# Will this change to a Trainium2 kernel pass its check?

The kernel runs 3 model parts in a row (whispe, codegen350, persimmon) on the 8 cores of one Trainium2 chip. It is written with Tile and Bass and kept as a source tree under src/, which a build step joins into one file. The check builds it, runs it in the instruction-level simulator with the race detector on, and compares the outputs with a reference. The source before the change passes.

## The change

~~~diff
--- a/src/codegen350/down.py
+++ b/src/codegen350/down.py
@@ -23,11 +23,11 @@
         (self.kit.nc.scalar.copy if n else self.kit.nc.vector.tensor_copy)(out, self.ps[t, n][:])
     def send(self):
         self.channel.swap(self.kit.live.got[self.j][:], self.part[:], "R (S p) t c -> S (R p) t c")
-    def ops(self, rank, patience, needs):
+    def ops(self, rank, patience, needs, behind):
         out, puts = [], []
         for t in range(2):
             for n in range(WIDTH // COLS):
-                mm = Op(PE, pe(*[COLS] * (HT + 1)), lambda t=t, n=n: self.matmuls(t, n), list(needs), rank, patience, POOLS[n])
+                mm = Op(PE, pe(*[COLS] * (HT + 1)), lambda t=t, n=n: self.matmuls(t, n), list(needs), rank, patience, POOLS[n], behind=behind)
                 puts.append(Op(ACT if n else DVE, act(COLS) if n else dve(COLS), lambda t=t, n=n: self.put(t, n), [mm], rank, frees=[mm]))
                 out.append(mm)
         self.sent = Op(NET, net(1.0), self.send, list(puts), rank)
--- a/src/codegen350/flow.py
+++ b/src/codegen350/flow.py
@@ -11,7 +11,7 @@
 from src.persimmon import enter as enter3
 from src.persimmon.merge import Merge
 from src.whispe import finish as finish1
-WEIGHTS = 25.0
+WEIGHTS = 23.5
 def run(kit):
     kit.arena.stage("codegen350.run")
     with Channel(kit, finish1.buffers(kit) + buffers(kit) + enter3.buffers(kit), 4) as channel:
@@ -29,18 +29,18 @@
     span = lambda j: (j * BLOCK, BLOCK)
     keys, first = qkv.Turned(kit, attend.SHAPE, qkv.K, 0, TOKENS), qkv.Turned(kit, attend.SHAPE, qkv.Q, *span(FIRST))
     last, values = qkv.Turned(kit, attend.SHAPE, qkv.Q, *span(LAST)), qkv.Values(kit, attend.SHAPE, qkv.V, 0, TOKENS)
-    out += [gate] + keys.ops(0, turn.puts) + first.ops(1, turn.puts) + values.ops(4, turn.puts) + last.ops(20, turn.puts)
+    out += [gate] + keys.ops(0, turn.puts) + first.ops(1, turn.puts) + values.ops(4, turn.puts) + last.ops(20, turn.puts, 0.3)
     one, zero = attend.block(kit, FIRST), attend.block(kit, LAST)
     ups = [Up(kit, FIRST), Up(kit, LAST)]
     downs = [Down(kit, j, channel) for j in (FIRST, LAST)]
     enter = enter3.Enter(kit, channel)
     out += one.ops(2, [values.last], keys.puts + first.puts)
     out += ups[0].ops(9, 0.0, None, one.exps, turn.puts)
-    out += downs[0].ops(11, 0.0, ups[0].gelus + [one.last])
+    out += downs[0].ops(11, 0.0, ups[0].gelus[:1], ups[0].gelus + [one.last])
     out += enter.ops(12, downs[0].sent)
     out += zero.ops(20, [values.last], keys.puts + last.puts, ups[0].gelus)
     out += ups[1].ops(24, 0.1, ups[0], zero.exps, ())
-    out += downs[1].ops(26, 0.1, ups[1].gelus + [zero.last])
+    out += downs[1].ops(26, 0.1, ups[1].gelus + [zero.last], [])
     out.append(Op(SP, 0.0, lambda: kit.stream.pump(4, gate=live.gate3), enter.totals))
     out += Merge(kit).ops(18, WEIGHTS, [enter.sent])
     return out
--- a/src/codegen350/qkv.py
+++ b/src/codegen350/qkv.py
@@ -3,6 +3,7 @@
 from src.common.planner import ACT, DVE, PE, Op, act, dve, pe
 from src.common.softmax import ROWS
 Q, K, V = range(3)
+PER = 2
 class Projection:
     def __init__(self, kit, shape, i, first, n):
         self.kit, self.shape, self.i, self.n = kit, shape, i, n
@@ -10,13 +11,18 @@
     def weight(self, k):
         at = (self.i * KT + k) * P
         return self.kit.stream.get("codegen350.qkvo")[:, at : at + P]
-    def matmuls(self):
-        self.ps = self.kit.ps("codegen350.scores", self.shape.scores, (P, self.n))
-        for k in range(KT):
+    def matmuls(self, part):
+        if part == 0:
+            self.ps = self.kit.ps("codegen350.scores", self.shape.scores, (P, self.n))
+        for k in range(part * PER, (part + 1) * PER):
             rhs = self.kit.live.h[:, k, self.span]
             self.kit.nc.tensor.matmul(self.ps[:], lhsT=self.weight(k), rhs=rhs, start=k == 0, stop=k == KT - 1)
-    def op(self, rank, needs):
-        return Op(PE, pe(*[self.n] * KT), self.matmuls, list(needs), rank, pool="scores")
+    def parts(self, rank, needs, patience):
+        out = []
+        for part in range(KT // PER):
+            after = out[-1:] + needs[part * PER : (part + 1) * PER]
+            out.append(Op(PE, pe(*[self.n] * PER), lambda part=part: self.matmuls(part), after, rank, patience, None if part else "scores"))
+        return out
 class Turned(Projection):
     def angles(self):
         kit = self.kit
@@ -32,24 +38,26 @@
         (lo, hi), live = ROWS[h], self.kit.live
         out = (live.q if self.i == Q else live.k)[h][lo:hi, self.span]
         (self.kit.nc.vector.tensor_copy if h else self.kit.nc.scalar.copy)(out, self.out[lo:hi, :])
-    def ops(self, rank, needs):
-        mm = self.op(rank, needs)
-        by = Op(DVE, dve(self.n, 2), self.angles, [mm], rank, frees=[mm])
+    def ops(self, rank, needs, patience=0.0):
+        mm = self.parts(rank, needs, patience)
+        by = Op(DVE, dve(self.n, 2), self.angles, mm[-1:], rank, frees=mm[:1])
         add = Op(PE, pe(self.n, self.n), self.add, [by], rank, pool="keys")
         self.puts = [Op(DVE if h else ACT, dve(self.n) if h else act(self.n), lambda h=h: self.put(h), [add], rank, frees=[add]) for h in range(2)]
-        return [mm, by, add] + self.puts
+        return [*mm, by, add] + self.puts
 class Values(Projection):
-    def matmuls(self):
-        self.ps = self.kit.ps("codegen350.scores", self.shape.scores, (P, TILES, 2, HEAD))
-        for t in range(TILES):
-            for k in range(KT):
-                lhs = self.kit.live.h[:, k, t * P : (t + 1) * P]
-                self.kit.nc.tensor.matmul(self.ps[:, t], lhsT=lhs, rhs=self.weight(k), start=k == 0, stop=k == KT - 1)
+    def matmuls(self, t):
+        if t == 0:
+            self.ps = self.kit.ps("codegen350.scores", self.shape.scores, (P, TILES, 2, HEAD))
+        for k in range(KT):
+            lhs = self.kit.live.h[:, k, t * P : (t + 1) * P]
+            self.kit.nc.tensor.matmul(self.ps[:, t], lhsT=lhs, rhs=self.weight(k), start=k == 0, stop=k == KT - 1)
     def put(self):
         out, src = self.kit.live.v[:].rearrange("p t h e -> p (t h) e"), self.ps[:].rearrange("p t h e -> p (t h) e")
         self.kit.nc.vector.tensor_copy(out[:, :, :HEAD], src)
     def ops(self, rank, needs):
-        mm = Op(PE, pe(*[P] * (KT * TILES)), self.matmuls, list(needs), rank, pool="scores")
-        self.last = Op(DVE, dve(TOKENS), self.put, [mm], rank, frees=[mm])
-        return [mm, self.last]
+        mm = []
+        for t in range(TILES):
+            mm.append(Op(PE, pe(*[P] * KT), lambda t=t: self.matmuls(t), mm[-1:] + list(needs), rank, 0.0, None if t else "scores"))
+        self.last = Op(DVE, dve(TOKENS), self.put, mm[-1:], rank, frees=mm[:1])
+        return mm + [self.last]
 
--- a/src/common/norms.py
+++ b/src/common/norms.py
@@ -7,9 +7,13 @@
         self.raw, self.mv = kit.sb(name + ".raw"), kit.sb(name + ".mv")
         self.mean, self.var, self.eps, self.neg, self.rstd, self.shift = (self.mv[lo:hi, i : i + 1] for i in range(6))
     def stats(self, parts):
+        for c, part in enumerate(parts):
+            self.part(c, part)
+        self.whole()
+    def part(self, c, x):
+        self.kit.nc.vector.bn_stats(self.raw[self.lo : self.hi, c, :], x)
+    def whole(self):
         nc, rows = self.kit.nc, slice(self.lo, self.hi)
-        for c, part in enumerate(parts):
-            nc.vector.bn_stats(self.raw[rows, c, :], part)
         nc.vector.bn_aggr(self.mv[rows, 0:2], self.raw[rows])
         nc.vector.tensor_scalar(self.eps, self.var, EPS, None, ALU.add)
     def total(self, x, junk):
--- a/src/common/planner.py
+++ b/src/common/planner.py
@@ -22,16 +22,17 @@
     pool: str = None
     frees: list = field(default_factory=list)
     ready: float = 0.0
+    behind: list = field(default_factory=list)
 def order(ops, pools):
-    end, busy, takes, freed_by = {}, defaultdict(float), defaultdict(list), {}
+    end, begun, busy, takes, freed_by = {}, {}, defaultdict(float), defaultdict(list), {}
     for op in ops:
         for taker in op.frees:
             freed_by[taker] = op
     left, out = list(ops), []
     def start(op):
-        if any(a not in end for a in op.after):
+        if any(a not in end for a in op.after + op.behind):
             return None
-        at = max([busy[op.engine], op.ready] + [end[a] + (HOP if a.engine != op.engine else 0.0) for a in op.after])
+        at = max([busy[op.engine], op.ready] + [begun[a] + 0.01 for a in op.behind] + [end[a] + (HOP if a.engine != op.engine else 0.0) for a in op.after])
         if op.pool and len(takes[op.pool]) >= pools[op.pool]:
             last = freed_by[takes[op.pool][-pools[op.pool]]]
             if last not in end:
@@ -43,7 +44,8 @@
         assert starts, "the stage's work waits for itself"
         _, _, at, i = min(starts)
         op = left.pop(i)
-        end[op] = busy[op.engine] = at + op.cost
+        begun[op], end[op] = at, at + op.cost
+        busy[op.engine] = end[op]
         if op.pool:
             takes[op.pool].append(op)
         out.append((at, op))
--- a/src/persimmon/enter.py
+++ b/src/persimmon/enter.py
@@ -25,13 +25,14 @@
         norm, n = self.norm, self.n
         self.kit.live.sum = {}
         totals = self.totals = [Op(PE, pe(*[COLS] * 3), lambda i=i: finish2.run(self.kit, FIRST, i, RINGS[i]), [got], rank, pool=POOLS[i]) for i in range(2)]
-        stats = Op(DVE, 1.5, lambda: norm.stats([self.part(0), self.part(1)]), totals, rank)
-        root = Op(POOL, 0.75, norm.root, [stats], rank)
+        stats = [Op(DVE, 0.65, lambda i=i: norm.part(i, self.part(i)), [totals[i]], rank) for i in range(2)]
+        stats.append(Op(DVE, 0.35, norm.whole, list(stats), rank))
+        root = Op(POOL, 0.75, norm.root, stats[-1:], rank)
         centers = [Op(DVE, dve(COLS), lambda: norm.center(n[LO:HI, :COLS], self.part(0)), [root], rank)]
         centers.append(Op(ACT, act(COLS), lambda: norm.center_act(n[LO:HI, COLS:], self.part(1)), [root], rank))
         self.sent = Op(NET, net(0.5), self.send, centers, rank)
         keeps = [Op(DVE if i else ACT, dve(COLS) if i else act(COLS), lambda i=i: finish2.keep(self.kit, FIRST, i), centers, rank + 1, frees=[totals[i]]) for i in range(2)]
-        return [*totals, stats, root, *centers, self.sent, *keeps, Op(POOL, 1.1, self.double, keeps, rank + 5)]
+        return [*totals, *stats, root, *centers, self.sent, *keeps, Op(POOL, 1.1, self.double, keeps, rank + 5)]
 def turn(kit):
     nc, live = kit.nc, kit.live
     live.ng = kit.sb("persimmon.h")
--- a/src/persimmon/merge.py
+++ b/src/persimmon/merge.py
@@ -28,8 +28,8 @@
     def ops(self, rank, ready, needs):
         out, tens = [], []
         for k in range(KT):
-            a = Op(ACT, act(HIDDEN), lambda k=k: self.scale(k), [], rank, 0.3, ready=ready + k)
-            out += [a, Op(DVE, 1.35, lambda k=k: self.add(k), [a], rank, 0.3)]
+            a = Op(ACT, act(HIDDEN), lambda k=k: self.scale(k), [], rank, 0.4, ready=ready + k)
+            out += [a, Op(DVE, 1.35, lambda k=k: self.add(k), [a], rank, 0.4)]
         for m in range(HT):
             tens.append(Op(PE, 0.45, lambda m=m: self.products(m), list(needs) + tens[-1:], rank, 0.3, ready=ready + KT))
         return out + tens + [Op(DVE, 0.15, self.bias, list(tens), rank)]
--- a/src/whispe/begin.py
+++ b/src/whispe/begin.py
@@ -26,10 +26,10 @@
     for j in range(BLOCKS):
         block = norm_a.Block(kit, j)
         ops += block.ops(ops[:1])
-        q, k, v = qkv.block(kit, j, block.puts)
-        ops += q + k + v
-        queries.append(q[1:])
-        keys += k[1:]
+        mine, q, k, v = qkv.block(kit, j, block.puts)
+        ops += mine
+        queries.append(q)
+        keys += k
         values += v
         roots = block.roots
     ones = Op(POOL, 1.6, lambda: softmax.ones(kit, kit.nc.gpsimd.memset), list(roots), 25)
--- a/src/whispe/qkv.py
+++ b/src/whispe/qkv.py
@@ -3,18 +3,20 @@
 from src.common.softmax import ROWS
 from src.whispe.attend import SHAPE
 Q, K, V = range(3)
+ORDER = ((0, 4, 1, 5), (2, 6, 3, 7))
 class Projection:
     def __init__(self, kit, i, at, n):
         self.kit, self.i, self.span = kit, i, slice(at, at + n)
         self.t = at // P
-    def matmuls(self):
+    def matmuls(self, parts):
         nc, h, w = self.kit.nc, self.kit.live.h, self.kit.stream.get("whispe.qkv")
         n = self.span.stop - self.span.start
-        self.ps = self.kit.ps("whispe.scores", SHAPE.scores, (P, 2, HEAD) if self.i == V else (P, n))
-        for k in range(KT):
+        if 0 in parts:
+            self.ps = self.kit.ps("whispe.scores", SHAPE.scores, (P, 2, HEAD) if self.i == V else (P, n))
+        for k in (k for part in parts for k in ORDER[part]):
             weight, tokens = w[:, (self.i * KT + k) * P : (self.i * KT + k + 1) * P], h[:, k, self.span]
             lhs, rhs = (tokens, weight) if self.i == V else (weight, tokens)
-            nc.tensor.matmul(self.ps[:], lhsT=lhs, rhs=rhs, start=k == 0, stop=k == KT - 1)
+            nc.tensor.matmul(self.ps[:], lhsT=lhs, rhs=rhs, start=k == ORDER[0][0], stop=k == ORDER[1][-1])
     def put(self, h):
         nc, live, (lo, hi) = self.kit.nc, self.kit.live, ROWS[h]
         dst, bias = (live.q, "whispe_b_q") if self.i == Q else (live.k, "whispe_b_k")
@@ -28,12 +30,17 @@
         self.kit.nc.vector.tensor_tensor(self.kit.live.v[:, self.t, :, :HEAD], self.ps[:], bias, ALU.add)
     def ops(self, needs, rank):
         n = self.span.stop - self.span.start
-        mm = Op(PE, pe(*[n] * KT), self.matmuls, needs, rank, pool="scores")
         if self.i == V:
-            return [mm, Op(DVE, dve(P), self.put_values, [mm], rank, frees=[mm])]
-        return [mm] + [Op(DVE if h else ACT, dve(n) if h else act(n), lambda h=h: self.put(h), [mm], rank, frees=[mm]) for h in range(2)]
+            mm = Op(PE, pe(*[n] * KT), lambda: self.matmuls((0, 1)), needs, rank, pool="scores")
+            self.puts = [Op(DVE, dve(P), self.put_values, [mm], rank, frees=[mm])]
+            return [mm] + self.puts
+        a = Op(PE, pe(*[n] * (KT // 2)), lambda: self.matmuls((0,)), [needs[k] for k in ORDER[0]], rank, pool="scores")
+        b = Op(PE, pe(*[n] * (KT // 2)), lambda: self.matmuls((1,)), [a] + [needs[k] for k in ORDER[1]], rank)
+        self.puts = [Op(DVE if h else ACT, dve(n) if h else act(n), lambda h=h: self.put(h), [b], rank, frees=[a]) for h in range(2)]
+        return [a, b] + self.puts
 def block(kit, j, needs):
-    q, k = (Projection(kit, i, j * BLOCK, BLOCK).ops(needs, 2 * j + 2) for i in (Q, K))
-    v = [op for t in range(BLOCK // P) for op in Projection(kit, V, j * BLOCK + t * P, P).ops(needs, 11)]
-    return q, k, v
+    parts = [Projection(kit, i, j * BLOCK, BLOCK) for i in (Q, K)]
+    parts += [Projection(kit, V, j * BLOCK + t * P, P) for t in range(BLOCK // P)]
+    ops = [op for p in parts for op in p.ops(needs, 11 if p.i == V else 2 * j + 2)]
+    return ops, parts[0].puts, parts[1].puts, [op for p in parts[2:] for op in p.puts]
 
~~~

## Review

The diff gives Op a field behind and lets Down.ops start its matmuls after only ups[0].gelus[:1], with the other gelus merely begun. What do the matmuls in src/codegen350/down.py read, in what order, and which pools do they take?

~~~text
$ cat -n src/codegen350/down.py | sed -n '1,50p'
1	from src.codegen350.attend import POOLS, RINGS
2	from src.codegen350.config import BLOCKS, HT
3	from src.common.dims import COLS, KT, P, WIDTH
4	from src.common.planner import ACT, DVE, NET, PE, Op, act, dve, net, pe
5	def buffers(kit):
6	    kit.live.got = [kit.sb("codegen350.got") for _ in range(BLOCKS)]
7	    return [t[:] for t in kit.live.got]
8	class Down:
9	    def __init__(self, kit, j, channel):
10	        self.kit, self.j, self.channel, self.ps = kit, j, channel, {}
11	        self.part = kit.sb("codegen350.part")
12	    def matmuls(self, t, n):
13	        kit, live = self.kit, self.kit.live
14	        w_o = kit.stream.get("codegen350.qkvo")[:, 3 * KT * P : 4 * KT * P]
15	        down = kit.stream.get("codegen350.down").rearrange("p (k c) -> p k c", c=WIDTH)
16	        rows, cols = slice(t * P, (t + 1) * P), slice(n * COLS, (n + 1) * COLS)
17	        ps = self.ps[t, n] = kit.ps(*RINGS[n], (P, COLS))
18	        for m in range(HT):
19	            kit.nc.tensor.matmul(ps[:], lhsT=live.hid[:, m, self.j, rows], rhs=down[:, m, cols], start=m == 0, stop=False)
20	        kit.nc.tensor.matmul(ps[:], lhsT=live.mix[:, self.j, rows], rhs=w_o[:, cols], start=False, stop=True)
21	    def put(self, t, n):
22	        out = self.part[:, t, n * COLS : (n + 1) * COLS]
23	        (self.kit.nc.scalar.copy if n else self.kit.nc.vector.tensor_copy)(out, self.ps[t, n][:])
24	    def send(self):
25	        self.channel.swap(self.kit.live.got[self.j][:], self.part[:], "R (S p) t c -> S (R p) t c")
26	    def ops(self, rank, patience, needs):
27	        out, puts = [], []
28	        for t in range(2):
29	            for n in range(WIDTH // COLS):
30	                mm = Op(PE, pe(*[COLS] * (HT + 1)), lambda t=t, n=n: self.matmuls(t, n), list(needs), rank, patience, POOLS[n])
31	                puts.append(Op(ACT if n else DVE, act(COLS) if n else dve(COLS), lambda t=t, n=n: self.put(t, n), [mm], rank, frees=[mm]))
32	                out.append(mm)
33	        self.sent = Op(NET, net(1.0), self.send, list(puts), rank)
34	        return out + puts + [self.sent]
~~~

The diff also changes order in src/common/planner.py so that an operation may start once each of its behind entries has begun. How does that file choose, sort and emit the operations, and what happens with ties and pools?

~~~text
$ cat -n src/common/planner.py | sed -n '1,75p'
1	from collections import defaultdict
2	from dataclasses import dataclass, field
3	PE, ACT, DVE, POOL, SP, NET = "PE", "ACT", "DVE", "POOL", "SP", "NET"
4	HOP = 0.08
5	TABLE = 1.3
6	def pe(*columns):
7	    return sum(n / 1950 + 0.01 for n in columns)
8	def act(n, count=1):
9	    return count * (0.2 + n * 0.00083)
10	def dve(n, count=1):
11	    return count * (0.08 + n * 0.00104)
12	def net(megabytes):
13	    return 3.5 + 3 * megabytes
14	@dataclass(eq=False)
15	class Op:
16	    engine: str
17	    cost: float
18	    emit: object
19	    after: list = field(default_factory=list)
20	    rank: float = 0.0
21	    patience: float = 0.0
22	    pool: str = None
23	    frees: list = field(default_factory=list)
24	    ready: float = 0.0
25	def order(ops, pools):
26	    end, busy, takes, freed_by = {}, defaultdict(float), defaultdict(list), {}
27	    for op in ops:
28	        for taker in op.frees:
29	            freed_by[taker] = op
30	    left, out = list(ops), []
31	    def start(op):
32	        if any(a not in end for a in op.after):
33	            return None
34	        at = max([busy[op.engine], op.ready] + [end[a] + (HOP if a.engine != op.engine else 0.0) for a in op.after])
35	        if op.pool and len(takes[op.pool]) >= pools[op.pool]:
36	            last = freed_by[takes[op.pool][-pools[op.pool]]]
37	            if last not in end:
38	                return None
39	            at = max(at, end[last] + HOP)
40	        return at
41	    while left:
42	        starts = [(at + op.patience, op.rank, at, i) for i, op in enumerate(left) if (at := start(op)) is not None]
43	        assert starts, "the stage's work waits for itself"
44	        _, _, at, i = min(starts)
45	        op = left.pop(i)
46	        end[op] = busy[op.engine] = at + op.cost
47	        if op.pool:
48	            takes[op.pool].append(op)
49	        out.append((at, op))
50	    out.sort(key=lambda x: x[0])
51	    return out, max(end.values())
52	def emit(ops, pools):
53	    ordered, length = order(ops, pools)
54	    for _, op in ordered:
55	        op.emit()
56	    print("PLAN", len(ops), round(length, 1), [round(at, 1) for at, op in ordered if op.engine == NET])
57	    return length
~~~

down.py lines 14 to 20 read live.hid for each m and live.mix last, and planner.py line 50 sorts emission by planned start time. Open hazards: a PSUM bank shared by interleaved groups, a part reading h before its writer, a ring slot blocking PE, and earlier Merge weights. From line 1 of down.py: what are POOLS, RINGS and SHAPE in src/codegen350/attend.py?

~~~text
$ cat -n src/codegen350/attend.py | sed -n '1,40p'
1	from src.codegen350.config import SCALE, TOKENS
2	from src.common import heads
3	SHAPE = heads.Shape("codegen350", TOKENS, True, SCALE, scores=(0, 1), keys=(2, 3), mixed=4, row=5)
4	RINGS = (("codegen350.scores", SHAPE.scores), ("codegen350.keys", SHAPE.keys))
5	POOLS = ("scores", "keys")
6	def block(kit, j):
7	    def put(j, turned):
8	        kit.nc.scalar.copy(kit.live.mix[:, j, :], turned[:].rearrange("p t q -> p (t q)"))
9	    return heads.Block(kit, SHAPE, j, put=put)
~~~

down.py did not show who writes live.hid. Following the ups[0].gelus argument in the flow.py hunk: on which engine does src/codegen350/up.py write live.hid, in which order are gelus listed, and do its matmuls hold pool slots?

~~~text
$ cat -n src/codegen350/up.py | sed -n '1,45p'
1	from src.codegen350.config import HIDDEN, HT
2	from src.common.dims import ACTF, BLOCK, KT, P
3	from src.common.planner import ACT, PE, TABLE, Op, act, pe
4	BANKS = (6, 7)
5	class Up:
6	    def __init__(self, kit, j):
7	        self.kit, self.j, self.ps = kit, j, {}
8	    def matmuls(self, m, part):
9	        kit, b = self.kit, m // 2
10	        w = kit.stream.get("codegen350.up").rearrange("p (k c) -> p k c", c=HIDDEN)
11	        if m % 2 == part == 0:
12	            self.ps[b] = kit.ps("codegen350.up", [BANKS[b]], (P, 2, BLOCK))
13	        for k in range(part * KT // 2, (part + 1) * KT // 2):
14	            rhs = kit.live.h[:, k, self.j * BLOCK : (self.j + 1) * BLOCK]
15	            kit.nc.tensor.matmul(self.ps[b][:, m % 2, :], lhsT=w[:, k, m * P : (m + 1) * P], rhs=rhs, start=k == 0, stop=k == KT - 1)
16	    def gelu(self, m):
17	        out, bias = self.kit.live.hid[:, m, self.j, :], self.kit.vecs.col("codegen350_b_up", m)
18	        self.kit.nc.scalar.activation(out, self.ps[m // 2][:, m % 2, :], ACTF.Gelu_apprx_tanh, bias=bias)
19	    def ops(self, rank, patience, before, exps, needs):
20	        out, self.gelus = [], []
21	        for m in range(HT):
22	            for part in range(2):
23	                after = out[-1:] + list(needs) + (before.gelus[m // 2 * 2 : m // 2 * 2 + 2] if before else [])
24	                out.append(Op(PE, pe(*[BLOCK] * (KT // 2)), lambda m=m, part=part: self.matmuls(m, part), after, rank, patience))
25	        for m, mm in enumerate(out[1::2]):
26	            cost = act(BLOCK) + (TABLE if exps and m == 0 else 0.0)
27	            self.gelus.append(Op(ACT, cost, lambda m=m: self.gelu(m), [mm] + list(exps) + self.gelus[-1:], rank + 1))
28	        return out + self.gelus
~~~

The flow.py hunk passes turn.puts, sliced per part in Projection.parts, as a wait for each pair of k, beside the part before it and, for part 0, a slot of the scores pool. What else does src/codegen350/flow.py put in the same stage, where is turn made, and which pools does emit get?

~~~text
$ cat -n src/codegen350/flow.py | sed -n '1,60p'
1	from src.codegen350 import attend, qkv
2	from src.codegen350.down import Down, buffers
3	from src.codegen350.config import TOKENS
4	from src.codegen350.enter import Turn
5	from src.codegen350.flow_dims import FIRST, LAST
6	from src.codegen350.up import Up
7	from src.common import planner
8	from src.common.dims import BLOCK
9	from src.common.exchange import Channel
10	from src.common.planner import SP, Op
11	from src.persimmon import enter as enter3
12	from src.persimmon.merge import Merge
13	from src.whispe import finish as finish1
14	WEIGHTS = 25.0
15	def run(kit):
16	    kit.arena.stage("codegen350.run")
17	    with Channel(kit, finish1.buffers(kit) + buffers(kit) + enter3.buffers(kit), 4) as channel:
18	        planner.emit(ops(kit, channel), {**attend.SHAPE.pools()})
19	def ops(kit, channel):
20	    live = kit.live
21	    live.hid, live.mix = kit.sb("codegen350.hid"), kit.sb("codegen350.mix")
22	    turn = Turn(kit)
23	    out = turn.ops(0)
24	    def behind():
25	        kit.stream.pump(4, gate=live.gate2)
26	        finish1.send(kit, channel, live.gate2)
27	        finish1.store(kit)
28	    gate = Op(SP, 0.0, behind, out[:1])
29	    span = lambda j: (j * BLOCK, BLOCK)
30	    keys, first = qkv.Turned(kit, attend.SHAPE, qkv.K, 0, TOKENS), qkv.Turned(kit, attend.SHAPE, qkv.Q, *span(FIRST))
31	    last, values = qkv.Turned(kit, attend.SHAPE, qkv.Q, *span(LAST)), qkv.Values(kit, attend.SHAPE, qkv.V, 0, TOKENS)
32	    out += [gate] + keys.ops(0, turn.puts) + first.ops(1, turn.puts) + values.ops(4, turn.puts) + last.ops(20, turn.puts)
33	    one, zero = attend.block(kit, FIRST), attend.block(kit, LAST)
34	    ups = [Up(kit, FIRST), Up(kit, LAST)]
35	    downs = [Down(kit, j, channel) for j in (FIRST, LAST)]
36	    enter = enter3.Enter(kit, channel)
37	    out += one.ops(2, [values.last], keys.puts + first.puts)
38	    out += ups[0].ops(9, 0.0, None, one.exps, turn.puts)
39	    out += downs[0].ops(11, 0.0, ups[0].gelus + [one.last])
40	    out += enter.ops(12, downs[0].sent)
41	    out += zero.ops(20, [values.last], keys.puts + last.puts, ups[0].gelus)
42	    out += ups[1].ops(24, 0.1, ups[0], zero.exps, ())
43	    out += downs[1].ops(26, 0.1, ups[1].gelus + [zero.last])
44	    out.append(Op(SP, 0.0, lambda: kit.stream.pump(4, gate=live.gate3), enter.totals))
45	    out += Merge(kit).ops(18, WEIGHTS, [enter.sent])
46	    return out
~~~

gelus run in m order on ACT, each after its own matmuls, and Up uses banks 6 and 7, apart from (0, 1) and (2, 3) of attend.py line 3; whether one slot fills a bank is still open. flow.py line 22 makes Turn from src/codegen350/enter.py. From the diff's needs[...] indexing: which lines build each puts list, and which k does each entry cover?

~~~text
$ grep -rnE 'puts\b|def (put|turn|double|ps|get|pump)\(|class (Turn|Block|Shape)|live\.h = |def pools|live\.h\[|BLOCK, |^KT|KT = |KT, ' src
src/common/flip.py:1:from src.common.dims import ACTF, ALU, BF16, KT, P
src/common/kit.py:12:    def ps(self, name, banks, shape, **kw):
src/common/dims.py:9:KT = WIDTH // P
src/common/vecs.py:19:    def turn(self, bank):
src/common/stream.py:28:    def pump(self, count, gate=None):
src/common/stream.py:45:    def get(self, name):
src/common/heads.py:2:from src.common.dims import ALU, BF16, BLOCK, COLS, HEAD, P
src/common/heads.py:8:class Shape:
src/common/heads.py:24:    def pools(self):
src/common/heads.py:90:        keys = [Op(PE, pe(BLOCK, BLOCK), lambda p=p: self.keys(p), [copy], rank, pool="keys") for p in range(self.pairs)]
src/common/heads.py:93:class Block:
src/common/heads.py:105:    def turn(self):
src/whispe/config.py:1:from src.common.dims import AXES, BLOCK, KT, OWN, P
src/whispe/norm_a.py:1:from src.common.dims import ACTF, ALU, BF16, BLOCK, KT, P, WIDTH
src/whispe/norm_a.py:14:    kit.live.h = kit.sb("whispe.h")
src/whispe/norm_a.py:40:class Block:
src/whispe/norm_a.py:48:    def put(self, k):
src/whispe/norm_a.py:49:        nc, out = self.kit.nc, self.kit.live.h[:, k, self.j * BLOCK : (self.j + 1) * BLOCK]
src/whispe/norm_a.py:59:        self.puts = [Op(DVE if k // 4 else ACT, dve(BLOCK) if k // 4 else act(BLOCK), lambda k=k: self.put(k), flips + needs, PER * self.j + 1) for k in range(KT)]
src/whispe/norm_a.py:60:        return out + self.puts
src/whispe/plan.py:2:from src.common.dims import BF16, BLOCK, CORES, F32, KT, P, WIDTH
src/whispe/plan.py:12:    Buf("whispe.h", (P, KT, TOKENS), BF16, BEGIN, BEGIN),
src/whispe/plan.py:22:    Buf("whispe.mix", (P, KT, ROWS), BF16, OUT, OUT),
src/whispe/plan.py:29:    Buf("whispe.h2", (P, KT, ROWS), BF16, OUT, FFN),
src/whispe/begin.py:29:        q, k, v = qkv.block(kit, j, block.puts)
src/whispe/ffn.py:1:from src.common.dims import ACTF, COLS, KT, P, WIDTH
src/whispe/out_proj.py:2:from src.common.dims import ALU, COLS, HALF, KT, OWN, P, WIDTH
src/whispe/qkv.py:1:from src.common.dims import ACTF, ALU, BLOCK, HEAD, KT, P
src/whispe/qkv.py:18:    def put(self, h):
src/whispe/qkv.py:36:    q, k = (Projection(kit, i, j * BLOCK, BLOCK).ops(needs, 2 * j + 2) for i in (Q, K))
src/persimmon/merge.py:1:from src.common.dims import ACTF, ALU, KT, P
src/persimmon/plan.py:2:from src.common.dims import BF16, BLOCK, COLS, CORES, F32, KT, OWN, P, WIDTH
src/persimmon/plan.py:9:    Buf("persimmon.w", (P, KT, HIDDEN), BF16, BEFORE, UP),
src/persimmon/plan.py:15:    Buf("persimmon.h", (P, KT, BLOCK), BF16, UP, UP),
src/persimmon/enter.py:4:from src.common.dims import BF16, BLOCK, COLS, KT, OWN, P, WIDTH
src/persimmon/enter.py:21:    def double(self):
src/persimmon/enter.py:35:def turn(kit):
src/persimmon/up.py:1:from src.common.dims import ACTF, ALU, BLOCK, KT, P
src/codegen350/down.py:3:from src.common.dims import COLS, KT, P, WIDTH
src/codegen350/down.py:21:    def put(self, t, n):
(70 lines in all)
~~~

norm_a.py lines 49 and 59 build entry k of block.puts for h[:, k] of one block, so the ORDER indexing in whispe/qkv.py fits; the capped list did not reach codegen350/enter.py. flow.py line 22 leads there: does turn.puts hold one entry per k, in order and over all tokens, as qkv.py's slice of needs assumes?

~~~text
$ cat -n src/codegen350/enter.py | sed -n '1,70p'
1	from src.codegen350.attend import POOLS, RINGS
2	from src.codegen350.config import ROWS, TILES, TOKENS
3	from src.common.dims import ACTF, ALU, BF16, COLS, HALF, KT, P
4	from src.common.norms import Norm
5	from src.common.planner import ACT, DVE, PE, Op, act, dve, pe
6	from src.whispe import finish as finish1
7	PAIRS = KT // 2
8	def buffers(kit):
9	    kit.live.rows2 = kit.sb("codegen350.all")
10	    return [kit.live.rows2[:]]
11	def run(kit, channel):
12	    live = kit.live
13	    parts = [ps[:ROWS, :] for ps in live.down]
14	    norm, n = Norm(kit, "codegen350.ln", 0, ROWS), kit.sb("codegen350.n")
15	    norm.stats(parts)
16	    norm.root()
17	    norm.center(n[:, :COLS], parts[0])
18	    norm.center_act(n[:, COLS:], parts[1])
19	    channel.gather(live.rows2[:], n[:], "R (b i) c -> S (R i) b c", i=HALF)
20	    finish1.run(kit)
21	class Turn:
22	    def __init__(self, kit):
23	        self.kit, self.ps = kit, {}
24	        self.h = kit.live.h = kit.sb("codegen350.h")
25	    def flip(self, b):
26	        kit = self.kit
27	        self.ps[b] = kit.ps(*RINGS[b % 2], (P, 2, TOKENS), dtype=BF16)
28	        for k in (2 * b, 2 * b + 1):
29	            for t in range(TILES):
30	                mm = kit.nc.tensor.transpose(self.ps[b][:, k % 2, t * P : (t + 1) * P], kit.live.rows2[:, t, k * P : (k + 1) * P], kit.consts.eye)
31	                if k == t == 0:
32	                    kit.live.gate2 = mm
33	    def put(self, k):
34	        nc, src, vec = self.kit.nc, self.ps[k // 2][:, k % 2, :], self.kit.vecs
35	        g, b = vec.col("codegen350_g_a", k), vec.col("codegen350_b_a", k)
36	        if k % 2:
37	            nc.scalar.activation(self.h[:, k, :], src, ACTF.Identity, bias=b, scale=g)
38	        else:
39	            nc.vector.tensor_scalar(self.h[:, k, :], src, g, b, ALU.mult, ALU.add)
40	    def ops(self, rank):
41	        out, self.puts = [], []
42	        for b in range(PAIRS):
43	            flip = Op(PE, pe(*[P] * (2 * TILES)), lambda b=b: self.flip(b), [], rank, pool=POOLS[b % 2])
44	            out.append(flip)
45	            for k in (2 * b, 2 * b + 1):
46	                cost = act(TOKENS) if k % 2 else dve(TOKENS)
47	                self.puts.append(Op(ACT if k % 2 else DVE, cost, lambda k=k: self.put(k), [flip], rank, frees=[flip]))
48	        return out + self.puts
~~~

Still open is how a PSUM slot is given and reclaimed, since parts of one accumulation now let other PE work between them. From line 12 of kit.py in the grep: how does kit.ps give a slot?

~~~text
$ cat -n src/common/kit.py | sed -n '1,45p'
1	from types import SimpleNamespace
2	from src.common.arena import Arena
3	from src.common.stream import Stream
4	class Kit:
5	    def __init__(self, tc, ins, outs, bufs, stages, loads):
6	        self.tc, self.nc, self.ins, self.outs = tc, tc.nc, ins, outs
7	        self.arena = Arena(tc, bufs, stages)
8	        self.stream = Stream(self, loads)
9	        self.live = SimpleNamespace()
10	    def sb(self, name):
11	        return self.arena.take(name)
12	    def ps(self, name, banks, shape, **kw):
13	        return self.arena.turn_of(name, banks, shape, **kw)
~~~

attend.py line 9 hands one block to heads.Block, whose last operation stands in the new behind list. From line 93 of heads.py in the grep: which operations take the scores and keys banks there?

~~~text
$ cat -n src/common/heads.py | sed -n '1,80p'
1	from dataclasses import dataclass
2	from src.common.dims import ALU, BF16, BLOCK, COLS, HEAD, P
3	from src.common.planner import ACT, DVE, NET, PE, TABLE, Op, act, dve, pe
4	from src.common.softmax import EXTRA, divide, exp, max_to_row, row_max
5	PITCH = HEAD + 2
6	STEPS = BLOCK // P
7	@dataclass(frozen=True)
8	class Shape:
9	    name: str
10	    tokens: int
11	    causal: bool
12	    scale: float
13	    scores: tuple
14	    keys: tuple
15	    mixed: int
16	    row: int
17	    def seen(self, t):
18	        return (t + 1) * P if self.causal else self.tokens
19	    def chunks(self, j):
20	        n = [self.seen(STEPS * j + i) for i in range(STEPS)]
21	        out = [[(i, 0, min(COLS, n[i]))] for i in range(STEPS)]
22	        rest = [(i, COLS, n[i] - COLS) for i in range(STEPS) if n[i] > COLS]
23	        return out + ([rest] if rest else [])
24	    def pools(self):
25	        return {"scores": len(self.scores), "keys": len(self.keys), "row": 1, "mixed": 1}
26	class Unit:
27	    def __init__(self, kit, a, j, h):
28	        self.kit, self.a, self.j, self.h = kit, a, j, h
29	        self.neg, self.ps, self.tiles = kit.sb(a.name + ".neg"), {}, {}
30	        self.chunks = a.chunks(j)
31	        split = len(self.chunks) > STEPS
32	        self.part = [kit.sb(a.name + ".max") for _ in range(2)] if split else [self.neg]
33	        self.pairs = a.seen(STEPS * j + 1) // (2 * P)
34	    def score(self, c):
35	        kit, a, nc, live = self.kit, self.a, self.kit.nc, self.kit.live
36	        ps = self.ps[c] = kit.ps(a.name + ".scores", a.scores, (P, COLS))
37	        for at, (i, first, n) in enumerate(self.chunks[c]):
38	            t = STEPS * self.j + i
39	            out, lhs = ps[:, at * n : (at + 1) * n], live.q[self.h][:, t * P : (t + 1) * P]
40	            nc.tensor.matmul(out, lhsT=lhs, rhs=live.k[self.h][:, first : first + n], start=True, stop=not a.causal, skip_group_check=True)
41	            if a.causal:
42	                nc.tensor.matmul(out[:, n - P :], lhsT=kit.consts.eye, rhs=kit.consts.mask, start=False, stop=True, skip_group_check=True)
43	    def max(self, c):
44	        i, _, n = self.chunks[c][0]
45	        m = len(self.chunks[c])
46	        row_max(self.kit, self.part[c // STEPS][:, i : i + m], self.ps[c][:, : m * n].rearrange("p (m n) -> p m n", m=m))
47	    def combine(self):
48	        self.kit.nc.vector.tensor_tensor(self.neg[:], self.part[0][:], self.part[1][:], ALU.min)
49	    def row(self):
50	        at = EXTRA[self.h]
51	        self.ps["row"] = self.kit.ps(self.a.name + ".row", [self.a.row], (P, BLOCK))
52	        for i in range(STEPS):
53	            max_to_row(self.kit, self.ps["row"][at : at + 1, i * P : (i + 1) * P], self.neg[:, i : i + 1], self.kit.consts.eye)
54	    def copy(self):
55	        at, j = EXTRA[self.h], self.j
56	        self.kit.nc.scalar.copy(self.kit.live.q[self.h][at : at + 1, j * BLOCK : (j + 1) * BLOCK], self.ps["row"][at : at + 1, :])
57	    def keys(self, pair):
58	        kit, a, j, nc, live = self.kit, self.a, self.j, self.kit.nc, self.kit.live
59	        ps = self.ps["keys", pair] = kit.ps(a.name + ".keys", a.keys, (P, 2, BLOCK))
60	        edge = a.causal and pair == j
61	        for i in range(2):
62	            t, c = 2 * pair + i, i * P if edge else 0
63	            rhs = live.q[self.h][:, j * BLOCK + c : (j + 1) * BLOCK]
64	            nc.tensor.matmul(ps[:, i, c:], lhsT=live.k[self.h][:, t * P : (t + 1) * P], rhs=rhs, start=True, stop=not edge, skip_group_check=True)
65	            if edge:
66	                nc.tensor.matmul(ps[:, i, c : c + P], lhsT=kit.consts.mask, rhs=kit.consts.eye, start=False, stop=True, skip_group_check=True)
67	    def exp(self, pair):
68	        kit, a, ps = self.kit, self.a, self.ps["keys", pair]
69	        p = self.tiles[pair] = kit.sb(a.name + ".p")
70	        if a.causal and pair == self.j:
71	            for i in range(2):
72	                exp(kit, p[:, i, i * P :], ps[:, i, i * P :], a.scale)
73	        else:
74	            exp(kit, p[:], ps[:], a.scale)
75	    def sums(self, block):
76	        a, h = self.a, self.h
77	        for i in range(STEPS):
78	            n = a.seen(STEPS * self.j + i) // P
79	            for t in range(n):
80	                lhs, rhs = self.tiles[t // 2][:, t % 2, i * P : (i + 1) * P], self.kit.live.v[:, t, h, : HEAD + 1]
~~~

codegen350/enter.py lines 42 to 47 list puts by k over all tokens, so Projection.parts slices them rightly; heads.py line 36 takes scores banks in the same ring, and its last was not in those lines. kit.py line 13 leads to Arena: does turn_of give one bank per slot?

~~~text
$ cat -n src/common/arena.py | sed -n '1,80p'
1	from dataclasses import dataclass
2	from math import prod
3	from src.common.dims import BANK, BF16, F32
4	LIMIT = 207 * 1024
5	@dataclass(frozen=True)
6	class Buf:
7	    name: str
8	    shape: tuple
9	    dtype: object
10	    first: str
11	    last: str
12	    count: int = 1
13	    @property
14	    def bytes(self):
15	        size = prod(self.shape[1:]) * (2 if self.dtype is BF16 else 4)
16	        return -(-size // 32) * 32
17	def plan(bufs, stages):
18	    at = {s: i for i, s in enumerate(stages)}
19	    slots = [(b, i) for b in bufs for i in range(b.count)]
20	    slots.sort(key=lambda x: (-(at[x[0].last] - at[x[0].first] + 1) * x[0].bytes, x[0].name, x[1]))
21	    placed, out = [], {}
22	    for b, i in slots:
23	        lo, hi = at[b.first], at[b.last]
24	        assert lo <= hi, b
25	        taken = sorted((o, o + n) for o, n, l, h in placed if l <= hi and lo <= h)
26	        off = 0
27	        for s, e in taken:
28	            if off + b.bytes <= s:
29	                break
30	            off = max(off, e)
31	        placed.append((off, b.bytes, lo, hi))
32	        out[b.name, i] = off
33	    top = max(o + n for o, n, _, _ in placed)
34	    assert top <= LIMIT, f"the plan needs {top} bytes per partition"
35	    return out
36	class Arena:
37	    def __init__(self, tc, bufs, stages):
38	        self.bufs = {b.name: b for b in bufs}
39	        assert len(self.bufs) == len(bufs)
40	        self.offsets = plan(bufs, stages)
41	        self.at = {s: i for i, s in enumerate(stages)}
42	        self.now = 0
43	        self.turn = {}
44	        self.tc = tc
45	    def open(self, stack):
46	        self.sbuf = stack.enter_context(self.tc.sbuf_pool(name="arena", bufs=1))
47	        self.psum = stack.enter_context(self.tc.psum_pool(name="banks", bufs=1))
48	        return self
49	    def stage(self, name):
50	        assert self.at[name] >= self.now
51	        self.now = self.at[name]
52	    def take(self, name):
53	        b = self.bufs[name]
54	        assert self.at[b.first] <= self.now <= self.at[b.last], f"{name} is not planned for stage {self.now}"
55	        n = self.turn[name] = self.turn.get(name, -1) + 1
56	        return self.sbuf.tile(list(b.shape), b.dtype, name=f"{name}_{n}".replace(".", "_"), offset=self.offsets[name, n % b.count])
57	    def bank(self, name, index, shape, dtype=F32):
58	        n = self.turn[name] = self.turn.get(name, -1) + 1
59	        return self.psum.tile(list(shape), dtype, name=f"{name}_{n}".replace(".", "_"), offset=index * BANK)
60	    def turn_of(self, name, banks, shape, dtype=F32):
61	        n = self.turn.get(name, -1) + 1
62	        return self.bank(name, banks[n % len(banks)], shape, dtype)
~~~

Earlier Merge work is open: the flow.py hunk lowers WEIGHTS, the ready time of Merge's ACT operations, while flow.py pumps loads at gate2 and gate3. From lines 28 and 45 of stream.py in the grep: can get be emitted ahead of the pump of its load?

~~~text
$ cat -n src/common/stream.py | sed -n '1,65p'
1	from dataclasses import dataclass
2	from src.common.arena import Buf
3	from src.common.dims import BF16, P
4	from src.common.order import wait_for
5	SLOT = 4096
6	SLOTS = 16
7	SEMS = 12
8	TICKS = 16
9	@dataclass
10	class Load:
11	    name: str
12	    last: str
13	    views: list
14	def bufs(loads, first):
15	    return [Buf(f"ring{s}", (P, SLOT), BF16, first, loads[s::SLOTS][-1].last) for s in range(SLOTS)]
16	class Stream:
17	    def __init__(self, kit, loads):
18	        self.kit, self.slots, self.loads, self.next, self.ring = kit, {}, loads, 0, 0
19	        self.sems = [kit.tc.alloc_semaphore(f"stream{i}") for i in range(SEMS)]
20	    def fetch(self, tile, pairs, queue, gate=None):
21	        sem = self.sems[self.ring % SEMS]
22	        self.ring += 1
23	        with self.kit.tc.tile_critical(name="fetch", done={(sem, TICKS * len(pairs)): [tile[:]]}) as section:
24	            for out, view in pairs:
25	                queue.dma_start(out=out, in_=view).then_inc(sem, TICKS)
26	        if gate is not None:
27	            wait_for(self.kit, section, gate, "the exchange has the DMA engines")
28	    def pump(self, count, gate=None):
29	        for load in self.loads[self.next : self.next + count]:
30	            slot, at, pairs = self.kit.arena.take(f"ring{self.next % SLOTS}"), 0, []
31	            for view in load.views:
32	                n = 1
33	                for x in view.shape[1:]:
34	                    n *= x
35	                dst = slot[:, at : at + n]
36	                if len(view.shape) == 3:
37	                    dst = dst.rearrange("p (a b) -> p a b", a=view.shape[1])
38	                pairs.append((dst, view))
39	                at += n
40	            assert at <= SLOT, load.name
41	            self.fetch(slot, pairs, self.kit.nc.sync, gate)
42	            gate = None
43	            self.slots[load.name] = slot
44	            self.next += 1
45	    def get(self, name):
46	        return self.slots[name]
~~~

arena.py line 59 places each PSUM tile at index * BANK; line 56 reuses bytes by count. stream.py lines 43 and 46 make get fail before its pump, and line 30 reuses slot next % SLOTS. Which loads are pumped and read where, and what do heads.py's exps and last wait for?

~~~text
$ grep -rnE 'stream\.(get|pump)|Load\(|lambda p=p:|self\.(exps|last) =|self\.copy,|self\.sums|self\.turn,|self\.put,' src
src/common/heads.py:89:        copy = Op(ACT, act(BLOCK), self.copy, [row], rank, frees=[row])
src/common/heads.py:90:        keys = [Op(PE, pe(BLOCK, BLOCK), lambda p=p: self.keys(p), [copy], rank, pool="keys") for p in range(self.pairs)]
src/common/heads.py:91:        ex = [Op(ACT, act(2 * BLOCK), lambda p=p: self.exp(p), [keys[p]], rank, frees=[keys[p]]) for p in range(self.pairs)]
src/common/heads.py:111:        self.exps = []
src/common/heads.py:125:            self.last = Op(NET, 0.0, lambda: self.send(self.j, self.rows), [div], rank + 1)
src/common/heads.py:127:        turn = Op(PE, pe(P, P), self.turn, [div], rank + 1, pool="keys")
src/common/heads.py:128:        self.last = Op(ACT, act(BLOCK), lambda: self.put(self.j, self.turned), [turn], rank + 1, frees=[turn])
src/whispe/config.py:15:    out = [Load("whispe.qkv", "whispe.begin", [k_tiles("w_q"), k_tiles("w_k"), k_tiles("w_v")])]
src/whispe/config.py:17:    out += [Load(f"whispe.o{h}", "whispe.out", [w_o[:, h * KT // 2 : (h + 1) * KT // 2, :]]) for h in range(2)]
src/whispe/config.py:21:        out.append(Load(f"whispe.up{c}", "whispe.ffn", [up[:, :, c * CHUNK : (c + 1) * CHUNK]]))
src/whispe/config.py:22:        out.append(Load(f"whispe.down{c}", "whispe.ffn", [down[:, c * per : (c + 1) * per, :]]))
src/whispe/flow.py:22:    kit.stream.pump(9)
src/whispe/flow.py:30:        kit.stream.pump(3)
src/whispe/begin.py:12:    kit.stream.pump(1)
src/whispe/begin.py:15:    kit.stream.pump(2)
src/whispe/begin.py:19:    kit.stream.pump(2)
src/whispe/begin.py:21:    kit.stream.pump(AHEAD - 4)
src/whispe/ffn.py:8:    w = kit.stream.get(f"whispe.up{c}").rearrange("p (k c) -> p k c", c=CHUNK)
src/whispe/ffn.py:18:    w = kit.stream.get(f"whispe.down{c}").rearrange("p (k c) -> p k c", c=WIDTH)
src/whispe/out_proj.py:35:            w = kit.stream.get(f"whispe.o{k // (KT // 2)}").rearrange("p (k c) -> p k c", c=WIDTH)
src/whispe/qkv.py:11:        nc, h, w = self.kit.nc, self.kit.live.h, self.kit.stream.get("whispe.qkv")
src/persimmon/down.py:7:    w = kit.stream.get(f"persimmon.down{n}").rearrange("p (k c) -> p k c", c=COLS)
src/persimmon/config.py:13:    out = [Load(f"persimmon.up{u}", "codegen350.run", [up[:, h + PAIR * u : h + PAIR * (u + 1), :] for h in (0, half)]) for u in range(half // PAIR)]
src/persimmon/config.py:14:    return out + [Load(f"persimmon.down{n}", "persimmon.down", [down[:, :, n * COLS : (n + 1) * COLS]]) for n in range(IN // COLS)]
src/persimmon/merge.py:7:    slot = kit.stream.get(f"persimmon.up{k // PAIR}").rearrange("p (k c) -> p k c", c=HIDDEN)
src/codegen350/down.py:14:        w_o = kit.stream.get("codegen350.qkvo")[:, 3 * KT * P : 4 * KT * P]
src/codegen350/down.py:15:        down = kit.stream.get("codegen350.down").rearrange("p (k c) -> p k c", c=WIDTH)
src/codegen350/config.py:16:        Load("codegen350.qkvo", "codegen350.run", [k_tiles("w_q"), k_tiles("w_k"), k_tiles("w_v"), k_tiles("w_o")]),
src/codegen350/config.py:17:        Load("codegen350.up", "codegen350.run", [k_tiles("w_up")]),
src/codegen350/config.py:18:        Load("codegen350.down", "codegen350.run", [k_tiles("w_down")]),
src/codegen350/flow.py:25:        kit.stream.pump(4, gate=live.gate2)
src/codegen350/flow.py:44:    out.append(Op(SP, 0.0, lambda: kit.stream.pump(4, gate=live.gate3), enter.totals))
src/codegen350/up.py:10:        w = kit.stream.get("codegen350.up").rearrange("p (k c) -> p k c", c=HIDDEN)
src/codegen350/qkv.py:12:        return self.kit.stream.get("codegen350.qkvo")[:, at : at + P]
src/codegen350/qkv.py:53:        self.last = Op(DVE, dve(TOKENS), self.put, [mm], rank, frees=[mm])
~~~

heads.py lines 127 and 128 show the block's last operation is an ACT copy after a PE turn; line 91 ties each exp to its keys. The loads are named, but slot numbers, sizes and the Merge's pump were not shown. Is the early Down start closed by emission order, and does anything left open outweigh it in the check?

## Verdict

1. The change splits projections into parts, starts Down's matmuls once ups[0].gelus[0] has ended and the other gelus and one.last have begun, splits statistics and moves Merge earlier. 2. Before, Down waited for all of ups[0].gelus and one.last to end. Now planner.order places it at least 0.01 after each has begun, and line 50 sorts emission by start. Each writer of live.hid (up.py 16-18) and live.mix (attend.py 8) is therefore emitted ahead of its reader (down.py 18-20), and Tile likely adds the wait. 3. Deadlock: each gelu follows its own PE matmuls (up.py 25-27), and one.last follows its PE turn (heads.py 127-128), so these stand ahead of Down on PE. 4. Parts: Turn.puts (codegen350/enter.py 40-47) and block.puts (norm_a.py 59) are indexed by k, so each part waits for what it reads. ORDER begins at k 0 and ends at 7, matching start and stop. 5. Banks: arena.py 59-62 gives each ring slot its own bank. Part 0 takes the slot and the diff's frees name part 0. 6. Open: a slot with two readers counts as freed by the later listed one (planner.py 27-29), so the next taker could be planned ahead of a delayed ACT reader; the order of exchanges on NET; the pump of Merge's weights before 23.5, where stream.get would fail. No printed line shows any of these firing. The early Down start weighs most and comes out ordered, so the kernel likely passes.

Forecast: passes.

## The check

~~~text
tile_stack_whispe_codegen350_persimmon.py: 45 modules, 1539 lines
Relative error of output 0 in the simulator: 3.339e-03
Relative error of output 1 in the simulator: 4.811e-03
Relative error of output 2 in the simulator: 5.610e-03
1 passed
~~~

## What the pass rests on

The result shows the changed kernel passing with output errors of 3.339e-03, 4.811e-03 and 5.610e-03, so the early Down start failed nowhere in the check. The hazards left open did not fire in it. The flow.py hunk holds the behind list of downs[0]. Does the kernel fail when that list alone is emptied?

The behind list of downs[0] keeps its matmuls, in emission order, after the writers of two of the tiles they read: each gelu of ups[0] that writes live.hid and the ACT copy that writes live.mix. With the list emptied, gelus[0] alone is awaited, and the planner likely places a Down matmul on PE 0.08 after it, ahead of gelus 2 and 3 or of one.last. The matmul should then read parts of live.hid or live.mix that are not written yet, a bad read.

~~~diff
--- a/src/codegen350/flow.py
+++ b/src/codegen350/flow.py
@@ -36,7 +36,7 @@
     enter = enter3.Enter(kit, channel)
     out += one.ops(2, [values.last], keys.puts + first.puts)
     out += ups[0].ops(9, 0.0, None, one.exps, turn.puts)
-    out += downs[0].ops(11, 0.0, ups[0].gelus[:1], ups[0].gelus + [one.last])
+    out += downs[0].ops(11, 0.0, ups[0].gelus[:1], [])
     out += enter.ops(12, downs[0].sent)
     out += zero.ops(20, [values.last], keys.puts + last.puts, ups[0].gelus)
     out += ups[1].ops(24, 0.1, ups[0], zero.exps, ())
~~~

The build likely goes through, and the simulator stops with a bad read at a matmul of src/codegen350/down.py, lines 19 or 20, on bytes of codegen350.hid or codegen350.mix that are uninitialized or another tensor's.

~~~text
tile_stack_whispe_codegen350_persimmon.py: 45 modules, 1539 lines
E   concourse.bass_interp.WorkerFailure: Worker process crashed during simulation: 1 (exit code 1), 2 (exit code 1), 3 (exit code 1), 4 (exit code 1), 5 (exit code 1), 6 (exit code 1), 7 (exit code 1), 8 (exit code 1)
E   Worker 1 raised RuntimeError: Attempt to read data for sbuf tensor codegen350_hid_0_1475 (id: 152) accessed memory that's potentially conflicting with
E     - whispe_n_4_294 (debug: Some(OpDebugInfo(OpDebugInfoData { op_name: None, tensorizer_id: None, filename: Some("tile_stack_whispe_codegen350_persimmon.py"), lineno: Some(78), bass_funcname: Some("common_arena__Arena.take"), kernel_name: Some("test_tile_stack_whispe_codegen350_persimmon:timed_kernel"), 
E    [len(self.mem_ids) = 216]
E   caused by RuntimeError: in instruction I-3854: OpDebugInfo(OpDebugInfoData { op_name: None, tensorizer_id: None, filename: Some("tile_stack_whispe_codegen350_persimmon.py"), lineno: Some(422), bass_funcname: Some("codegen350_down__Down.matmuls"), kernel_name: Some("test_tile_stack_whispe_codegen350_persimmon:timed_kernel"), 
E   (The other workers' errors are in this exception's `raised`, and on stderr.)
1 failed
~~~

## Why

In src/codegen350/flow.py the changed downs[0] is planned to start after the end of ups[0].gelus[0] and, through behind, at least 0.01 after every gelu of ups[0] and one.last have begun. src/common/planner.py sorts operations by planned start before emitting them, so these writers of live.hid and live.mix are emitted before the matmuls of downs[0] that read them. The full change passed. With the behind list alone emptied, worker 1 failed in Down.matmuls: its read of codegen350_hid_0_1475 met bytes potentially conflicting with whispe_n_4_294. The runs do not isolate which gelu was missing, whether one.last and live.mix needed the list, or what the change's other parts contribute. In these runs, downs[0] held where its start was tied to all of ups[0].gelus and one.last, and failed where it was tied to the first gelu alone.

Read before the verdict: src/codegen350/down.py:1-50, src/common/planner.py:1-75, src/codegen350/attend.py:1-40, src/codegen350/up.py:1-45, src/codegen350/flow.py:1-60, src/codegen350/enter.py:1-70, src/common/kit.py:1-45, src/common/heads.py:1-80, src/common/arena.py:1-80, src/common/stream.py:1-65.
